# Will this change to a Trainium2 kernel pass its check?

The kernel runs 3 model parts in a row (pe, gru, lumina) on the 8 cores of one Trainium2 chip. It is written with Tile and Bass and kept as a source tree under src/, which a build step joins into one file. The check builds it, runs it in the instruction-level simulator with the race detector on, and compares the outputs with a reference. The source before the change passes.

## The change

~~~diff
--- a/src/common/softmax.py
+++ b/src/common/softmax.py
@@ -1,19 +1,17 @@
 from src.common.names import ACT, AXIS, P
 class Pass:
     def __init__(self, banks):
-        self.banks, self.count, self.written, self.read, self.before = banks, 0, {}, {}, None
+        self.banks, self.count, self.written, self.read = banks, 0, {}, {}
     def take(self, k):
         u = self.count
         self.count += 1
-        if u == 0 and self.before:
-            k.pe.after(*self.before)
         if u >= len(self.banks):
             k.pe.after(*self.read[u - len(self.banks)])
         return u, self.banks[u % len(self.banks)]
 def max_unit(k, ring, q, keys, k0, n, out):
     nc = k.nc
     u, bank = ring.take(k)
-    ps = k.sb.bank(bank, 2)
+    ps = k.sb.bank(bank, -(-n // 512))
     for at in range(0, n, 512):
         m = min(512, n - at)
         inst = nc.tensor.matmul(ps[:, at : at + m], lhsT=q, rhs=keys[:, k0 + at : k0 + at + m], start=True, stop=True)
--- a/src/pe/attention.py
+++ b/src/pe/attention.py
@@ -1,29 +1,39 @@
 from src.common import banks, softmax, tables
 from src.common.names import AXIS, P
 from src.pe.config import CHUNKS, SCALE, TILES
-PIECES = ((0, 640), (640, 640))
-BANKS_MAX, BANKS_SCORE, BANKS_OUT = banks.of("max")[::2], banks.of("score"), banks.of("out")
+PIECES = ((0, 512), (512, 768))
+BANKS_MAX, BANKS_SCORE, BANKS_OUT, BANKS_EARLY = banks.of("max")[::2], banks.of("score"), banks.of("out"), banks.of("tile")
 JOBS = [(j, h) for j in range(len(CHUNKS)) for h in range(2)]
 LEAD = 1
+EARLY = 2
 LATER = (1, 3)
 class State:
-    def __init__(self):
+    def __init__(self, k):
         self.max_ring, self.score_ring = softmax.Pass(BANKS_MAX), softmax.Pass(BANKS_SCORE)
+        self.early_ring = softmax.Pass(BANKS_EARLY)
         self.rows, self.scored, self.weighed, self.inverse, self.divided = {}, {}, {}, {}, {}
-def max_units(k, s, job):
+        self.first, self.maxes = [], []
+        for i, job in enumerate(JOBS):
+            first, second, finish = max_units(k, self, job, self.early_ring if i < EARLY else self.max_ring)
+            (self.first if i < EARLY else self.maxes).extend(first)
+            self.maxes += [*second, finish]
+    def early(self, k, count):
+        for _ in range(count):
+            self.first.pop(0)()
+def max_units(k, s, job, ring):
     sb, nc = k.sb, k.nc
     j, h = job
     _, _, t0, n, _, _ = CHUNKS[j]
     tiles = n // P
     def unit(t, i):
         k0, width = PIECES[i]
-        softmax.max_unit(k, s.max_ring, sb.pe_qa[:, h, t0 + t * P : t0 + (t + 1) * P], sb.pe_ka[:, h], k0, width, sb.pe_m2[:, h, t, i : i + 1])
+        softmax.max_unit(k, (ring, s.max_ring)[i], sb.pe_qa[:, h, t0 + t * P : t0 + (t + 1) * P], sb.pe_ka[:, h], k0, width, sb.pe_m2[:, h, t, i : i + 1])
     def finish():
         m = sb.pe_m1[:, h, 0:tiles]
         k.dve.after(*s.max_ring.read[s.max_ring.count - 1])
         mark = k.dve.mark(nc.vector.reduce_max(out=m, in_=sb.pe_m2[:, h, 0:tiles], axis=AXIS.X))
         s.rows[job] = softmax.max_rows(k, m, mark, tiles, s.max_ring, sb.pe_qa[64:65, h, t0 : t0 + n], k.dve)
-    return [lambda t=t, i=i: unit(t, i) for i in range(2) for t in range(tiles)] + [finish]
+    return [lambda t=t: unit(t, 0) for t in range(tiles)], [lambda t=t: unit(t, 1) for t in range(tiles)], finish
 def units_of(job):
     tiles = 512 // CHUNKS[job[0]][3]
     return [(job, t, tiles) for t in range(0, TILES, tiles)]
@@ -64,27 +74,22 @@
         k.pool.after(k.dve, s.divided[job])
         k.x.scatter(f"mix{j}", sb.pe_mixall[:, :, own : own + each], sb.pe_mix[:, :, own : own + each])
 def begin(k, p, n):
-    s = State()
-    s.maxes = [call for job in JOBS for call in max_units(k, s, job)]
-    for t in (0, 1):
-        p.turns[t, 1].hold(k.pe)
-    p.turns[0, 0].hold(k.pe)
+    for which in range(2):
+        p.turns[0, which].hold(k.pe)
     k.pe.after(k.pool, p.blank)
     k.pe.after(k.act, n.copied[TILES - 1])
-    early, s.max_ring = s.max_ring, softmax.Pass(BANKS_MAX[:1])
-    for _ in range(4):
-        s.maxes.pop(0)()
-    early.before, s.max_ring = s.max_ring.read[3], early
-    return s
+    return State(k)
 def run(k, p, s):
-    p.turns[2, 1].hold(k.pe)
+    for i in (1, 2):
+        p.turns[i, 1].hold(k.pe)
     for which in range(2):
         k.pe.after(k.act, p.raw[2, which])
+    k.pe.after(*s.early_ring.read[s.early_ring.count - 1])
     tables.use(k, tables.ATTENTION)
     maxes = s.maxes
     units = [unit for job in JOBS for unit in units_of(job)]
     later = {}
-    for _ in range(9 - 4):
+    for _ in range(5):
         maxes.pop(0)()
     p.rest()
     for _ in range(LEAD):
--- a/src/pe/first.py
+++ b/src/pe/first.py
@@ -22,6 +22,7 @@
     def fold(self):
         self.scaled, self.bias = project.fold(self.k, self.loads.qkv, self.loads.early)
     def ready(self, i):
+        self.k.pe.after(self.k.act, self.bias)
         self.k.pe.after(self.k.act, self.n.copied[min(4 * i + 3, TILES - 1)])
         self.k.pe.after(self.k.dve, self.scaled)
     def product(self, i, which):
@@ -36,8 +37,8 @@
         self.make = self.angles.spread(self.k, [(sb.pe_angn[:, a, c[0] : c[0] + c[1]], by_block(out, c)) for a, out in enumerate((sb.pe_cosT, sb.pe_sinT))])
     def table(self, i):
         self.tables[i] = self.make()
-    def rotate(self, i, which, bank=None):
-        project.turn(self.k, self.p, i, CHUNKS[i], self.tables[i], which, bank)
+    def rotate(self, i, which, bank=None, line=None):
+        project.turn(self.k, self.p, i, CHUNKS[i], self.tables[i], which, line or self.k.act, bank)
 def run(k, loads):
     f = First(k, loads)
     f.p.blank = blank(k)
@@ -49,51 +50,55 @@
         f.turn(t)
         f.stats(t + 2)
     f.scale(3)
-    f.fold()
     f.turn(3)
     f.stats(5)
     f.scale(4)
+    f.fold()
+    f.spread(0)
+    f.turn(4)
+    f.scale(5)
+    f.stats(6)
     f.ready(0)
     f.product(0, 1)
-    f.turn(4)
+    f.turn(5)
+    f.table(0)
     f.product(0, 0)
-    f.stats(6)
-    f.scale(5)
-    f.turn(5)
-    f.value_product(0)
     f.stats(7)
+    f.spread(1)
     f.scale(6)
     f.turn(6)
-    f.spread(0)
     f.stats(8)
     f.scale(7)
     f.turn(7)
-    f.table(0)
+    f.value_product(0)
+    f.table(1)
     f.stats(9)
-    f.spread(1)
+    f.spread(2)
     f.scale(8)
+    f.turn(8)
     f.ready(1)
     f.product(1, 1)
-    f.turn(8)
     f.scale(9)
+    f.turn(9)
+    f.rotate(0, 1)
+    f.rotate(0, 0, line=k.dve)
+    f.values(0)
     f.product(1, 0)
-    f.rotate(0, 1)
-    f.turn(9)
-    f.rotate(0, 0)
-    f.values(0)
-    f.value_product(1)
-    f.table(1)
-    f.spread(2)
+    f.table(2)
     f.rotate(1, 1)
+    s = attention.begin(k, f.p, f.n)
+    s.early(k, 2)
     f.ready(2)
     f.product(2, 1)
-    s = attention.begin(k, f.p, f.n)
+    s.early(k, 2)
+    f.rotate(2, 1)
     f.product(2, 0)
-    f.table(2)
+    s.early(k, 2)
+    f.value_product(1)
+    s.early(k, 2)
     f.rotate(1, 0)
     f.values(1)
     f.value_product(2)
-    f.rotate(2, 1)
     p = f.p
     k.norms, p.last, p.angles = f.n, f.marks[2], f.tables[2]
     def rest():
--- a/src/pe/layer.py
+++ b/src/pe/layer.py
@@ -17,7 +17,7 @@
     loads = Loads(k)
     load.x_tiles(k, loads.x)
     consts.load(k, loads.consts)
-    load.projection_weights(k, loads.qkv)
+    load.projection_weights(k, loads.qkv, loads.x[0])
     vectors.load_early(k, loads.early)
     load.angles(k, loads.angles)
     vectors.load_late(k, loads.late)
--- a/src/pe/load.py
+++ b/src/pe/load.py
@@ -13,7 +13,8 @@
     mine = x[bass.ds(k.pid, 1)]
     batch.load(nc.sync, sb.pe_xo[:, 0], mine[0:1, 0:8].squeeze(0))
     batch.load(nc.sync, sb.pe_xo[0:32, 1], mine[0:1, 8:10].squeeze(0))
-def projection_weights(k, batch):
+def projection_weights(k, batch, first):
+    first.done(k.act)
     for i, name in enumerate(("pe_w_q", "pe_w_k", "pe_w_v")):
         batch.load(k.nc.scalar, k.sb.w_qkv[:, i], k.ins[name][:, :].rearrange("(p k) n -> p k n", k=8))
 def output_weights(k):
--- a/src/pe/project.py
+++ b/src/pe/project.py
@@ -50,7 +50,7 @@
             at = t0 + t * P
             inst = nc.tensor.matmul(ps[:, t * P : (t + 1) * P], lhsT=sb.pe_hT[:, c, at : at + P], rhs=sb.w_qkv[:, 2, c], start=(c == 0), stop=(c == KC - 1))
     return k.pe.mark(inst)
-def turn(k, s, i, chunk, tables, which, bank=None):
+def turn(k, s, i, chunk, tables, which, line, bank=None):
     sb = k.sb
     _, _, t0, n, _, _ = chunk
     cols, dst = slice(t0, t0 + n), (sb.pe_qa, sb.pe_ka)[which]
@@ -59,7 +59,7 @@
     mark = rope.products(k, sb.pe_qb[:, i % 2, which, 0:n], (k.act, s.raw[i, which]), sb.pe_cosT[:, cols], sb.pe_sinT[:, cols], t1, t2, before.turned if before else None)
     if before:
         before.hold(k.pe)
-    outs = [(slice(0, 64), dst[0:64, 0, cols], k.act), (slice(64, 128), dst[0:64, 1, cols], k.act)]
+    outs = [(slice(0, 64), dst[0:64, 0, cols], line), (slice(64, 128), dst[0:64, 1, cols], line)]
     s.turns[i, which] = rope.add(k, mark, BANKS_TURN[which] if bank is None else bank, n, t1, t2, outs)
 def values(k, s, i, chunk, mark, bias):
     nc, sb = k.nc, k.sb
~~~

## Review

The diff raises the attention max units taken before attention.run from four to eight, adds an early ring on the "tile" banks for them, and reorders src/pe/first.py. Starting from the hunks of src/pe/first.py: what does each method of First wait for, and what stood in the old order of run?

~~~text
$ cat -n src/pe/first.py | sed -n '1,80p'
1	from src.common import banks, rope, tables
2	from src.pe import attention, norm, project
3	from src.pe.config import CHUNKS, TILES, by_block
4	IDLE = {0: 10, 1: 3, 2: 3, 3: 3}
5	def blank(k):
6	    nc, sb = k.nc, k.sb
7	    k.pool.chain(nc.gpsimd.memset(sb.pe_va[:, :, 64:192], 1.0))
8	    k.pool.chain(nc.gpsimd.memset(sb.pe_qa[64:128, :, :], 0.0))
9	    return k.pool.chain(nc.gpsimd.memset(sb.pe_ka[64:128, :, :], 1.0))
10	class First:
11	    def __init__(self, k, loads):
12	        self.k, self.loads, self.n, self.p = k, loads, norm.Norm(), project.Chunks()
13	        self.angles, self.marks, self.tables = rope.Tables(k.sb.pe_angx, project.BANK_SPARE), {}, {}
14	    def stats(self, *tiles):
15	        for t in tiles:
16	            norm.stats(self.k, self.n, t, self.loads.x[t])
17	            norm.rows(self.k, self.n, t)
18	    def scale(self, t):
19	        norm.scale(self.k, self.n, t)
20	    def turn(self, t):
21	        norm.turn(self.k, self.n, t, banks.of("tile"), project.BANK_SPARE, IDLE.get(t, 0))
22	    def fold(self):
23	        self.scaled, self.bias = project.fold(self.k, self.loads.qkv, self.loads.early)
24	    def ready(self, i):
25	        self.k.pe.after(self.k.act, self.n.copied[min(4 * i + 3, TILES - 1)])
26	        self.k.pe.after(self.k.dve, self.scaled)
27	    def product(self, i, which):
28	        project.product(self.k, self.p, i, CHUNKS[i], which)
29	    def value_product(self, i):
30	        self.marks[i] = project.value_product(self.k, self.p, i, CHUNKS[i])
31	    def values(self, i):
32	        project.values(self.k, self.p, i, CHUNKS[i], self.marks[i], self.bias)
33	    def spread(self, i):
34	        sb, c = self.k.sb, CHUNKS[i]
35	        self.loads.angles.done(self.k.pool)
36	        self.make = self.angles.spread(self.k, [(sb.pe_angn[:, a, c[0] : c[0] + c[1]], by_block(out, c)) for a, out in enumerate((sb.pe_cosT, sb.pe_sinT))])
37	    def table(self, i):
38	        self.tables[i] = self.make()
39	    def rotate(self, i, which, bank=None):
40	        project.turn(self.k, self.p, i, CHUNKS[i], self.tables[i], which, bank)
41	def run(k, loads):
42	    f = First(k, loads)
43	    f.p.blank = blank(k)
44	    tables.use(k, tables.GATES)
45	    loads.consts.done(k.pe)
46	    f.stats(0, 1)
47	    for t in range(3):
48	        f.scale(t)
49	        f.turn(t)
50	        f.stats(t + 2)
51	    f.scale(3)
52	    f.fold()
53	    f.turn(3)
54	    f.stats(5)
55	    f.scale(4)
56	    f.ready(0)
57	    f.product(0, 1)
58	    f.turn(4)
59	    f.product(0, 0)
60	    f.stats(6)
61	    f.scale(5)
62	    f.turn(5)
63	    f.value_product(0)
64	    f.stats(7)
65	    f.scale(6)
66	    f.turn(6)
67	    f.spread(0)
68	    f.stats(8)
69	    f.scale(7)
70	    f.turn(7)
71	    f.table(0)
72	    f.stats(9)
73	    f.spread(1)
74	    f.scale(8)
75	    f.ready(1)
76	    f.product(1, 1)
77	    f.turn(8)
78	    f.scale(9)
79	    f.product(1, 0)
80	    f.rotate(0, 1)
~~~

First.ready waits on ACT and DVE for PE, spread and table pass one make at a time, and line 13 gives the rope tables BANK_SPARE; the lines end at 80. Following project.product, project.turn and BANK_SPARE from those lines: which banks do they use, and what orders each evacuation, bias and overwrite?

~~~text
$ cat -n src/pe/project.py | sed -n '1,80p'
1	from src.common import banks, rope
2	from src.common.names import ACT, ALU, P
3	from src.pe.config import KC
4	BANK_Q, BANK_K, BANKS_TURN, BANK_V, BANK_SPARE = (banks.of(n) for n in ("q", "k", "pair", "v", "spare"))
5	def fold(k, weights, early):
6	    nc, sb = k.nc, k.sb
7	    weights.done(k.pe)
8	    early.done(k.pe)
9	    ps, pv = sb.bank(BANK_Q), sb.bank(BANK_K)[:, 0:P]
10	    for i in range(2):
11	        for c in range(KC):
12	            nc.tensor.matmul(ps[:, i : i + 1], lhsT=sb.w_qkv[:, i, c], rhs=sb.v_ba[:, c : c + 1], start=(c == 0), stop=False)
13	        inst = nc.tensor.matmul(ps[:, i : i + 1], lhsT=sb.v_bqkv[:, i], rhs=sb.k_ones[0:1, 0:1], start=False, stop=True)
14	    qk = k.pe.mark(inst)
15	    for c in range(KC):
16	        nc.tensor.matmul(pv, lhsT=sb.v_ba[:, c : c + 1].broadcast_to([P, P]), rhs=sb.w_qkv[:, 2, c], start=(c == 0), stop=False)
17	    v = k.pe.mark(nc.tensor.matmul(pv, lhsT=sb.k_ones[0:1, :], rhs=sb.v_bqkv[:, 2], start=False, stop=True))
18	    early.done(k.dve)
19	    gains = k.dve.mark(nc.vector.tensor_copy(sb.v_gaf[:, :], sb.v_ga[:, :]))
20	    k.dve.after(k.pe, qk)
21	    nc.vector.tensor_copy(sb.v_cqk[:, :], ps[:, 0:2])
22	    k.act.after(k.pe, v)
23	    bias = k.act.mark(nc.scalar.copy(sb.pe_cvb[:, :], pv))
24	    k.dve.after(k.pe, v)
25	    k.dve.after(k.dve, gains)
26	    for c in range(KC):
27	        inst = nc.vector.tensor_scalar_mul(sb.w_qkv[:, :, c], sb.w_qkv[:, :, c], sb.v_gaf[:, c : c + 1])
28	    return k.dve.mark(inst), bias
29	class Chunks:
30	    def __init__(self):
31	        self.raw, self.turns, self.values = {}, {}, {}
32	def product(k, s, i, chunk, which):
33	    nc, sb = k.nc, k.sb
34	    _, _, t0, n, _, _ = chunk
35	    ps = sb.bank((BANK_Q, BANK_K)[which])[:, 0:n]
36	    k.pe.after(k.act, s.raw.get((i - 1, which)))
37	    for c in range(KC):
38	        inst = nc.tensor.matmul(ps, lhsT=sb.w_qkv[:, which, c], rhs=sb.pe_hT[:, c, t0 : t0 + n], start=(c == 0), stop=(c == KC - 1))
39	    k.act.after(k.pe, k.pe.mark(inst))
40	    before = s.turns.get((i - 2, which))
41	    k.act.after(k.dve, before.raw if before else None)
42	    s.raw[i, which] = k.act.mark(nc.scalar.activation(out=sb.pe_qb[:, i % 2, which, 0:n], in_=ps, func=ACT.Identity, bias=sb.v_cqk[:, which : which + 1], scale=1.0))
43	def value_product(k, s, i, chunk):
44	    nc, sb = k.nc, k.sb
45	    _, _, t0, n, _, _ = chunk
46	    ps = sb.bank(BANK_V)[:, 0:n]
47	    k.pe.after(k.dve, s.values.get(i - 1))
48	    for t in range(n // P):
49	        for c in range(KC):
50	            at = t0 + t * P
51	            inst = nc.tensor.matmul(ps[:, t * P : (t + 1) * P], lhsT=sb.pe_hT[:, c, at : at + P], rhs=sb.w_qkv[:, 2, c], start=(c == 0), stop=(c == KC - 1))
52	    return k.pe.mark(inst)
53	def turn(k, s, i, chunk, tables, which, bank=None):
54	    sb = k.sb
55	    _, _, t0, n, _, _ = chunk
56	    cols, dst = slice(t0, t0 + n), (sb.pe_qa, sb.pe_ka)[which]
57	    k.dve.after(k.act, tables)
58	    before, t1, t2 = s.turns.get((i - 1, which)), sb.pe_t1[:, which, 0:n], sb.pe_t2[:, which, 0:n]
59	    mark = rope.products(k, sb.pe_qb[:, i % 2, which, 0:n], (k.act, s.raw[i, which]), sb.pe_cosT[:, cols], sb.pe_sinT[:, cols], t1, t2, before.turned if before else None)
60	    if before:
61	        before.hold(k.pe)
62	    outs = [(slice(0, 64), dst[0:64, 0, cols], k.act), (slice(64, 128), dst[0:64, 1, cols], k.act)]
63	    s.turns[i, which] = rope.add(k, mark, BANKS_TURN[which] if bank is None else bank, n, t1, t2, outs)
64	def values(k, s, i, chunk, mark, bias):
65	    nc, sb = k.nc, k.sb
66	    _, _, t0, n, _, _ = chunk
67	    ps = sb.bank(BANK_V)[:, 0:n].rearrange("p (t f) -> p t f", f=P)
68	    a, tiles = t0 // P, n // P
69	    k.dve.after(k.pe, mark)
70	    k.dve.after(k.act, bias)
71	    for h, at in ((0, 0), (1, 192)):
72	        add = sb.pe_cvb[:, 64 * h : 64 * h + 64].unsqueeze(1).broadcast_to([P, tiles, 64])
73	        inst = nc.vector.tensor_tensor(out=sb.pe_va[:, a : a + tiles, at : at + 64], in0=ps[:, :, 64 * h : 64 * h + 64], in1=add, op=ALU.add)
74	    s.values[i] = k.dve.mark(inst)
~~~

project.py writes Q, K, V, pair and spare banks; fold's bias copy on ACT reads BANK_K (lines 9, 23), and the new ready waits for that mark, while old turn(3) stood after fold. Following banks.of from lines 4 and the diff: which numbers do tile, q, k, pair, v, spare, max, score and out hold?

~~~text
$ grep -rnE . src/common/banks.py
1:from src.common.stages import STAGES
2:ROWS = (
3:    ("tile", (0, 1), "start", "qkv", ()),
4:    ("q", (2,), "start", "qkv", ()),
5:    ("k", (3,), "start", "qkv", ()),
6:    ("pair", (4, 5), "start", "qkv", ()),
7:    ("v", (6,), "start", "qkv", ()),
8:    ("spare", (7,), "start", "qkv", ()),
9:    ("max", (0, 1, 2, 3), "qkv", "att", ("tile", "q", "k")),
10:    ("score", (4, 5), "att", "att", ()),
11:    ("out", (6, 7), "att", "att", ()),
12:    ("own", (2, 3), "wo", "wo", ()),
13:    ("wo", (0, 1, 2, 3), "wo", "wo", ("own",)),
14:    ("norm", (4, 5), "wo", "wo", ()),
15:    ("mod", (7,), "wo", "up", ()),
16:    ("warm_wo", (6,), "wo", "wo", ()),
17:    ("up", (0, 1, 2, 3, 6, 7, 4, 5), "up", "up", ("mod",)),
18:    ("down", (0, 1, 2, 3), "down", "down", ()),
19:    ("rows0", (4, 7), "gru_out", "gru_out", ()),
20:    ("gate_rx", (0, 1), "gru", "gru", ()),
21:    ("gate_z", (2, 3), "gru", "gru", ()),
22:    ("gate_h", (4,), "gru", "gru", ()),
23:    ("state", (5, 6), "down", "gru", ()),
24:    ("warm_gru", (7,), "gru", "gru", ()),
25:    ("shift", (7, 3), "gru", "gru", ("gate_z", "warm_gru")),
26:    ("angles", (1,), "gru", "gru", ("gate_rx",)),
27:    ("late", (1, 3), "gru", "gru_out", ("gate_rx", "gate_z", "shift", "angles")),
28:    ("norm_x", (0, 2), "gru_out", "l_in", ()),
29:    ("rows1_late", (5,), "gru_out", "l_in", ()),
30:    ("warm_in", (3,), "l_in", "l_in", ()),
31:    ("pack", (0, 1, 2), "l_qkv", "l_qkv", ()),
32:    ("mean", (3, 4, 5), "l_qkv", "l_qkv", ()),
33:    ("l_v", (6, 7), "l_qkv", "l_qkv", ()),
34:    ("l_score", (0, 1, 2), "l_att", "l_att", ()),
35:    ("l_max", (3, 4, 5), "l_att", "l_att", ()),
36:    ("l_out", (3, 4, 5), "l_att", "l_att", ("l_max",)),
37:    ("l_row", (6, 7), "l_att", "l_att", ()),
38:    ("warm_att", (7,), "l_att", "l_att", ("l_row",)),
39:    ("early", (7,), "l_att", "l_att", ("l_row", "warm_att")),
40:    ("part", (0, 1, 2, 6), "l_wo", "l_wo", ()),
(62 lines in all)
~~~

From norm.scale and norm.turn, called in src/pe/first.py lines 19 and 21: which engines copy the turned tiles, out of which bank, and what does the copied mark cover once the max units reuse the tile banks?

~~~text
$ cat -n src/pe/norm.py | sed -n '1,80p'
1	from src.common import consts
2	from src.common.warm import warm
3	from src.common.names import ALU
4	from src.pe.config import CHUNKS, EPS, KC
5	class Norm:
6	    def __init__(self):
7	        self.stats, self.roots, self.rows, self.turned, self.copied = {}, {}, {}, {}, {}
8	def stats(k, s, t, x_batch):
9	    nc, sb, slot = k.nc, k.sb, t % 3
10	    x = sb.pe_x[:, t]
11	    x_batch.done(k.dve)
12	    nc.vector.bn_stats(sb.v_st[:, slot, 0], x[:, 0:512])
13	    m = k.dve.mark(nc.vector.bn_stats(sb.v_st[:, slot, 1], x[:, 512:1024]))
14	    k.dve.after(k.dve, m)
15	    s.stats[t] = k.dve.mark(nc.vector.bn_aggr(sb.v_mv[:, slot], sb.v_st[:, slot].rearrange("p a b -> p (a b)")))
16	def rows(k, s, t):
17	    nc, sb, slot = k.nc, k.sb, t % 3
18	    rs = sb.v_rs[:, slot : slot + 1]
19	    k.pool.after(k.dve, s.stats[t])
20	    k.pool.chain(nc.gpsimd.tensor_scalar_add(rs, sb.v_mv[:, slot, 1:2], EPS))
21	    s.roots[t] = k.pool.mark(consts.inverse_root(k, rs, 1))
22	def scale(k, s, t):
23	    nc, sb, slot = k.nc, k.sb, t % 3
24	    k.dve.after(k.pool, s.roots[t])
25	    k.dve.after(k.dve, s.stats[t])
26	    k.dve.after(k.pe, s.turned.get(t - 4))
27	    s.rows[t] = k.dve.mark(
28	        nc.vector.tensor_scalar(out=sb.pe_hn[:, t % 4], in0=sb.pe_x[:, t], scalar1=sb.v_mv[:, slot, 0:1], scalar2=sb.v_rs[:, slot : slot + 1], op0=ALU.subtract, op1=ALU.mult)
29	    )
30	def turn(k, s, t, banks, spare, idle):
31	    nc, sb, bank = k.nc, k.sb, banks[t % 2]
32	    ps = sb.bank_bf(bank).rearrange("p (k t) -> p k t", k=KC)
33	    warm(k, spare, idle)
34	    k.pe.after(k.dve, s.rows[t])
35	    k.pe.after(k.act, s.copied.get(t - 2))
36	    for c in range(KC):
37	        inst = nc.tensor.transpose(ps[:, c], sb.pe_hn[:, t % 4, c:1024:KC], sb.k_ident[:, :])
38	    s.turned[t] = k.pe.mark(inst)
39	    first, blocks, at, n, _, _ = CHUNKS[min(t // 4, 2)]
40	    dst = sb.pe_hT[:, :, at : at + n].rearrange("p k (c i b) -> p k i c b", c=8, i=blocks)[:, :, t - first]
41	    k.act.after(k.pe, s.turned[t])
42	    s.copied[t] = k.act.mark(nc.scalar.copy(dst, ps.rearrange("p k (c b) -> p k c b", b=16)))
~~~

From the diff hunk of src/common/softmax.py: which engine reads each max unit, what does ring.read hold, and how does max_rows use the ring's banks and the semaphores?

~~~text
$ cat -n src/common/softmax.py | sed -n '1,75p'
1	from src.common.names import ACT, AXIS, P
2	class Pass:
3	    def __init__(self, banks):
4	        self.banks, self.count, self.written, self.read, self.before = banks, 0, {}, {}, None
5	    def take(self, k):
6	        u = self.count
7	        self.count += 1
8	        if u == 0 and self.before:
9	            k.pe.after(*self.before)
10	        if u >= len(self.banks):
11	            k.pe.after(*self.read[u - len(self.banks)])
12	        return u, self.banks[u % len(self.banks)]
13	def max_unit(k, ring, q, keys, k0, n, out):
14	    nc = k.nc
15	    u, bank = ring.take(k)
16	    ps = k.sb.bank(bank, 2)
17	    for at in range(0, n, 512):
18	        m = min(512, n - at)
19	        inst = nc.tensor.matmul(ps[:, at : at + m], lhsT=q, rhs=keys[:, k0 + at : k0 + at + m], start=True, stop=True)
20	    ring.written[u] = k.pe.mark(inst)
21	    k.dve.after(k.pe, ring.written[u])
22	    ring.read[u] = (k.dve, k.dve.mark(nc.vector.reduce_max(out=out, in_=ps[:, 0:n], axis=AXIS.X)))
23	def max_rows(k, m, mark, count, ring, q_row, copier):
24	    nc = k.nc
25	    u, bank = ring.take(k)
26	    ps = k.sb.bank(bank)[64:65, 0 : count * P]
27	    k.pe.after(k.dve, mark)
28	    for i in range(count):
29	        inst = nc.tensor.matmul(ps[:, i * P : (i + 1) * P], lhsT=m[:, i : i + 1], rhs=k.sb.k_minus[:, :], start=True, stop=True)
30	    ring.written[u] = k.pe.mark(inst)
31	    copier.after(k.pe, ring.written[u])
32	    copy = nc.scalar.copy if copier is k.act else nc.vector.tensor_copy
33	    ring.read[u] = (copier, copier.mark(copy(q_row, ps)))
34	    return ring.read[u][1]
35	def score_unit(k, ring, q, keys, n, scale, probs, probs_free):
36	    nc = k.nc
37	    u, bank = ring.take(k)
38	    ps = k.sb.bank(bank)[:, 0 : len(keys) * n].rearrange("p (t n) -> p t n", n=n)
39	    for t, tile in enumerate(keys):
40	        inst = nc.tensor.matmul(ps[:, t], lhsT=tile, rhs=q, start=True, stop=True)
41	    ring.written[u] = k.pe.mark(inst)
42	    k.act.after(k.pe, ring.written[u])
43	    k.act.after(*probs_free)
44	    ring.read[u] = (k.act, k.act.mark(nc.scalar.activation(out=probs, in_=ps, func=ACT.Exp, scale=scale)))
45	    return ring.read[u][1]
46	def value_unit(k, out, values, probs, probs_mark, first, last):
47	    k.pe.after(k.act, probs_mark)
48	    return k.pe.mark(k.nc.tensor.matmul(out, lhsT=values, rhs=probs, start=first, stop=last))
49	def halves(odd):
50	    return (slice(64, 128), slice(0, 64)) if odd else (slice(0, 64), slice(64, 128))
51	def log(k, out, sums):
52	    return k.nc.scalar.activation(out=out, in_=sums, func=ACT.Ln)
53	def inverse(k, out, logs):
54	    return k.nc.scalar.activation(out=out, in_=logs, func=ACT.Exp, scale=-1.0)
~~~

From the diff hunks of src/pe/attention.py: in which order does begin take units, which banks do the score and output units use, and which waits stand before them?

~~~text
$ cat -n src/pe/attention.py | sed -n '1,80p'
1	from src.common import banks, softmax, tables
2	from src.common.names import AXIS, P
3	from src.pe.config import CHUNKS, SCALE, TILES
4	PIECES = ((0, 640), (640, 640))
5	BANKS_MAX, BANKS_SCORE, BANKS_OUT = banks.of("max")[::2], banks.of("score"), banks.of("out")
6	JOBS = [(j, h) for j in range(len(CHUNKS)) for h in range(2)]
7	LEAD = 1
8	LATER = (1, 3)
9	class State:
10	    def __init__(self):
11	        self.max_ring, self.score_ring = softmax.Pass(BANKS_MAX), softmax.Pass(BANKS_SCORE)
12	        self.rows, self.scored, self.weighed, self.inverse, self.divided = {}, {}, {}, {}, {}
13	def max_units(k, s, job):
14	    sb, nc = k.sb, k.nc
15	    j, h = job
16	    _, _, t0, n, _, _ = CHUNKS[j]
17	    tiles = n // P
18	    def unit(t, i):
19	        k0, width = PIECES[i]
20	        softmax.max_unit(k, s.max_ring, sb.pe_qa[:, h, t0 + t * P : t0 + (t + 1) * P], sb.pe_ka[:, h], k0, width, sb.pe_m2[:, h, t, i : i + 1])
21	    def finish():
22	        m = sb.pe_m1[:, h, 0:tiles]
23	        k.dve.after(*s.max_ring.read[s.max_ring.count - 1])
24	        mark = k.dve.mark(nc.vector.reduce_max(out=m, in_=sb.pe_m2[:, h, 0:tiles], axis=AXIS.X))
25	        s.rows[job] = softmax.max_rows(k, m, mark, tiles, s.max_ring, sb.pe_qa[64:65, h, t0 : t0 + n], k.dve)
26	    return [lambda t=t, i=i: unit(t, i) for i in range(2) for t in range(tiles)] + [finish]
27	def units_of(job):
28	    tiles = 512 // CHUNKS[job[0]][3]
29	    return [(job, t, tiles) for t in range(0, TILES, tiles)]
30	def score(k, s, job, t, tiles):
31	    sb, (j, h) = k.sb, job
32	    _, _, t0, n, _, _ = CHUNKS[j]
33	    probs = (sb.pe_PT0, sb.pe_PT1)[h]
34	    if t == 0:
35	        k.pe.after(k.dve, s.rows[job])
36	    free = (k.pe, s.weighed.get((j - 1, h, t + tiles - 1)))
37	    keys = [sb.pe_ka[:, h, u * P : (u + 1) * P] for u in range(t, t + tiles)]
38	    s.scored[job, t] = softmax.score_unit(k, s.score_ring, sb.pe_qa[:, h, t0 : t0 + n], keys, n, SCALE, probs[:, t : t + tiles, 0:n], free)
39	def value(k, s, job, t, tiles):
40	    sb, (j, h) = k.sb, job
41	    n = CHUNKS[j][3]
42	    probs = (sb.pe_PT0, sb.pe_PT1)[h]
43	    if t == 0:
44	        k.pe.after(k.dve, s.divided.get((j - 1, h)))
45	    for u in range(t, t + tiles):
46	        s.weighed[j, h, u] = softmax.value_unit(k, sb.bank(BANKS_OUT[h])[:, 0:n], sb.pe_va[:, u, h * P : h * P + P], probs[:, u, 0:n], s.scored[job, t], u == 0, u == TILES - 1)
47	def invert(k, s, job):
48	    sb, (j, h) = k.sb, job
49	    n = CHUNKS[j][3]
50	    mine, sums = softmax.halves(h == 1)
51	    k.act.after(k.pe, s.weighed[j, h, TILES - 1])
52	    k.act.after(k.dve, s.divided.get((j - 1, h)))
53	    k.act.chain(softmax.log(k, sb.pe_ln[mine, 0:n], sb.bank(BANKS_OUT[h])[sums, 0:n]))
54	    s.inverse[job] = k.act.mark(softmax.inverse(k, sb.pe_rl[mine, 0:n], sb.pe_ln[mine, 0:n]))
55	def divide(k, s, job):
56	    sb, (j, h) = k.sb, job
57	    _, _, _, n, each, own = CHUNKS[j]
58	    mine = softmax.halves(h == 1)[0]
59	    src = sb.bank(BANKS_OUT[h])[mine, 0:n].rearrange("p (c w) -> p c w", w=each)
60	    rec = sb.pe_rl[mine, 0:n].rearrange("p (c w) -> p c w", w=each)
61	    k.dve.after(k.act, s.inverse[job])
62	    s.divided[job] = k.dve.mark(k.nc.vector.tensor_mul(sb.pe_mix[mine, :, own : own + each], src, rec))
63	    if h == 1:
64	        k.pool.after(k.dve, s.divided[job])
65	        k.x.scatter(f"mix{j}", sb.pe_mixall[:, :, own : own + each], sb.pe_mix[:, :, own : own + each])
66	def begin(k, p, n):
67	    s = State()
68	    s.maxes = [call for job in JOBS for call in max_units(k, s, job)]
69	    for t in (0, 1):
70	        p.turns[t, 1].hold(k.pe)
71	    p.turns[0, 0].hold(k.pe)
72	    k.pe.after(k.pool, p.blank)
73	    k.pe.after(k.act, n.copied[TILES - 1])
74	    early, s.max_ring = s.max_ring, softmax.Pass(BANKS_MAX[:1])
75	    for _ in range(4):
76	        s.maxes.pop(0)()
77	    early.before, s.max_ring = s.max_ring.read[3], early
78	    return s
79	def run(k, p, s):
80	    p.turns[2, 1].hold(k.pe)
~~~

tile holds banks 0 and 1, max uses 0-1 and 2-3, pair 4-5, spare 7; early units write one bank each after copied[9], and run waits for the last early DVE read before piece 1. From rope.add and hold in src/pe/project.py lines 59-63: what do turned, raw and hold name when line is DVE, and who guards the angle tiles?

~~~text
$ cat -n src/common/rope.py | sed -n '1,80p'
1	from src.common.names import P
2	class Tables:
3	    def __init__(self, wide, bank):
4	        self.wide, self.bank, self.turned, self.copied = wide, bank, 0, 0
5	    def add(self, k, jobs):
6	        self.spread(k, jobs)()
7	    def spread(self, k, jobs):
8	        nc, sb = k.nc, k.sb
9	        k.pool.after(k.pe, self.turned)
10	        for i, (angles, _) in enumerate(jobs):
11	            n = angles.shape[1]
12	            for h in range(2):
13	                src = angles.unsqueeze(3).broadcast_to([P, n, 32, 2])
14	                spread = k.pool.mark(nc.gpsimd.tensor_copy(self.wide[:, 4 * i : 4 * i + n, h], src))
15	        return lambda: self.turn(k, jobs, spread)
16	    def turn(self, k, jobs, spread):
17	        nc, sb = k.nc, k.sb
18	        k.pe.after(k.pool, spread)
19	        k.pe.after(k.act, self.copied)
20	        ps = sb.bank_bf(self.bank)
21	        for i, (angles, _) in enumerate(jobs):
22	            for t in range(angles.shape[1]):
23	                src = self.wide[:, 4 * i + t].rearrange("p h i two -> p (h i two)")
24	                inst = nc.tensor.transpose(ps[:, (4 * i + t) * P : (4 * i + t + 1) * P], src, sb.k_ident[:, :])
25	        self.turned = k.pe.mark(inst)
26	        k.act.after(k.pe, self.turned)
27	        for i, (angles, out) in enumerate(jobs):
28	            cols = ps[:, 4 * i * P : (4 * i + angles.shape[1]) * P]
29	            self.copied = k.act.mark(nc.scalar.copy(out, cols.rearrange("p (t c b) -> p t c b", c=8, b=16)))
30	        return self.copied
31	class Turn:
32	    def __init__(self, raw, turned, read):
33	        self.raw, self.turned, self.read = raw, turned, read
34	    def hold(self, line):
35	        for pair in self.read:
36	            line.after(*pair)
37	def products(k, raw, raw_mark, cos, sin, t1, t2, free):
38	    k.dve.after(*raw_mark)
39	    k.dve.after(k.pe, free)
40	    k.nc.vector.tensor_mul(t1, raw, cos)
41	    return k.dve.mark(k.nc.vector.tensor_mul(t2, raw, sin))
42	def add(k, mark, bank, n, t1, t2, outs):
43	    nc, sb = k.nc, k.sb
44	    ps = sb.bank(bank)[:, 0:n]
45	    k.pe.after(k.dve, mark)
46	    nc.tensor.matmul(ps, lhsT=sb.k_ident[:, :], rhs=t1, start=True, stop=False)
47	    turned = k.pe.mark(nc.tensor.matmul(ps, lhsT=sb.k_turn[:, :], rhs=t2, start=False, stop=True))
48	    read = []
49	    for rows, dst, line in outs:
50	        line.after(k.pe, turned)
51	        read.append((line, line.mark((nc.scalar.copy if line is k.act else nc.vector.tensor_copy)(dst, ps[rows]))))
52	    return Turn(mark, turned, read)
~~~

norm.turn shows ACT copies tile banks under copied, and softmax reads max units on DVE. From first.done(k.act) in the diff and loads.x[t] in src/pe/first.py line 16: where are done, after, mark, chain and load defined, so that semaphore counts can be read?

~~~text
$ grep -rnE 'def (done|after|mark|chain|load|hold|bank|x_tiles|projection_weights)\(|class |projection_weights|loads\.x|\bmax_unit\(|Pass\(|\.before\b' src
src/main.py:11:class Kern:
src/pe/first.py:10:class First:
src/pe/first.py:16:            norm.stats(self.k, self.n, t, self.loads.x[t])
src/pe/norm.py:5:class Norm:
src/pe/layer.py:10:class Loads:
src/pe/layer.py:18:    load.x_tiles(k, loads.x)
src/pe/layer.py:20:    load.projection_weights(k, loads.qkv)
src/pe/layer.py:28:    loads.x[TILES - 1].done(k.sp)
src/pe/layer.py:62:    gru_layer.prefetch(k, lumina_load.projection_weights(k))
src/pe/mlp.py:49:class RowsOf:
src/pe/project.py:29:class Chunks:
src/pe/attention.py:9:class State:
src/pe/attention.py:11:        self.max_ring, self.score_ring = softmax.Pass(BANKS_MAX), softmax.Pass(BANKS_SCORE)
src/pe/attention.py:20:        softmax.max_unit(k, s.max_ring, sb.pe_qa[:, h, t0 + t * P : t0 + (t + 1) * P], sb.pe_ka[:, h], k0, width, sb.pe_m2[:, h, t, i : i + 1])
src/pe/attention.py:74:    early, s.max_ring = s.max_ring, softmax.Pass(BANKS_MAX[:1])
src/pe/attention.py:77:    early.before, s.max_ring = s.max_ring.read[3], early
src/pe/load.py:4:def x_tiles(k, batches):
src/pe/load.py:16:def projection_weights(k, batch):
src/gru/output.py:4:class Output:
src/gru/layer.py:16:class Entry:
src/gru/layer.py:35:class Early:
src/gru/steps.py:8:class Steps:
src/common/arena.py:16:class Arena:
src/common/arena.py:31:    def bank(self, first, count=1):
src/common/lines.py:1:class Line:
src/common/lines.py:7:    def mark(self, inst):
src/common/lines.py:11:    def chain(self, inst):
src/common/lines.py:15:    def after(self, line, value):
src/common/lines.py:19:class Batch:
src/common/lines.py:22:    def load(self, engine, out, in_):
src/common/lines.py:26:    def done(self, line):
src/common/stream.py:2:class Stream:
src/common/results.py:2:class Rows:
src/common/consts.py:20:def load(k, batch):
src/common/rope.py:2:class Tables:
src/common/rope.py:31:class Turn:
src/common/rope.py:34:    def hold(self, line):
src/common/exchange.py:1:class Exchange:
src/common/softmax.py:2:class Pass:
src/common/softmax.py:4:        self.banks, self.count, self.written, self.read, self.before = banks, 0, {}, {}, None
(50 lines in all)
~~~

rope.add marks each copy on its own line, and hold waits on both, so a DVE copy is held too; Tables guards wide by turned and bank 7 by copied. From Line and Batch in that grep: how do after, mark and done count, and can done on ACT be met by other increments?

~~~text
$ cat -n src/common/lines.py | sed -n '1,40p'
1	class Line:
2	    def __init__(self, tc, engine, name):
3	        self.e, self.name = engine, name
4	        self.sem = tc.alloc_semaphore(f"line_{name}")
5	        self.n = 0
6	        self.seen = {}
7	    def mark(self, inst):
8	        inst.then_inc(self.sem, 1)
9	        self.n += 1
10	        return self.n
11	    def chain(self, inst):
12	        value = self.mark(inst)
13	        self.after(self, value)
14	        return value
15	    def after(self, line, value):
16	        if value and self.seen.get(line.name, 0) < value:
17	            self.e.wait_ge(line.sem, value)
18	            self.seen[line.name] = value
19	class Batch:
20	    def __init__(self, tc, name):
21	        self.name, self.sem, self.n = name, tc.alloc_semaphore(f"batch_{name}"), 0
22	    def load(self, engine, out, in_):
23	        engine.dma_start(out=out, in_=in_).then_inc(self.sem, 16)
24	        self.n += 16
25	        return self
26	    def done(self, line):
27	        if line.seen.get(self.name, 0) < self.n:
28	            line.e.wait_ge(self.sem, self.n)
29	            line.seen[self.name] = self.n
~~~

The earlier output of src/pe/attention.py ended at line 80, inside run. From the run hunk: what follows the holds, which positions in maxes does later rely on, and where do the first Q and K reads of chunks 1 and 2 wait?

~~~text
$ cat -n src/pe/attention.py | sed -n '79,130p'
79	def run(k, p, s):
80	    p.turns[2, 1].hold(k.pe)
81	    for which in range(2):
82	        k.pe.after(k.act, p.raw[2, which])
83	    tables.use(k, tables.ATTENTION)
84	    maxes = s.maxes
85	    units = [unit for job in JOBS for unit in units_of(job)]
86	    later = {}
87	    for _ in range(9 - 4):
88	        maxes.pop(0)()
89	    p.rest()
90	    for _ in range(LEAD):
91	        maxes.pop(0)()
92	    for i in range(len(units) + 2 + LATER[-1]):
93	        if i < len(units):
94	            score(k, s, *units[i])
95	        if maxes:
96	            maxes.pop(0)()
97	        if 2 <= i < len(units) + 2:
98	            job, t, tiles = units[i - 2]
99	            k.pe.after(k.dve, p.values[2] if t + tiles > 8 else None)
100	            value(k, s, job, t, tiles)
101	            if t + tiles == TILES:
102	                later[i + LATER[0]] = lambda job=job: invert(k, s, job)
103	                later[i + LATER[1]] = lambda job=job: divide(k, s, job)
104	        if i in later:
105	            later[i]()
106	    return s
~~~

The first.py output stopped at line 80, inside run. From rest in the diff hunk: where do the rotates of chunk 2 and the moved rotate(1, 0) stand?

~~~text
$ cat -n src/pe/first.py | sed -n '80,120p'
80	    f.rotate(0, 1)
81	    f.turn(9)
82	    f.rotate(0, 0)
83	    f.values(0)
84	    f.value_product(1)
85	    f.table(1)
86	    f.spread(2)
87	    f.rotate(1, 1)
88	    f.ready(2)
89	    f.product(2, 1)
90	    s = attention.begin(k, f.p, f.n)
91	    f.product(2, 0)
92	    f.table(2)
93	    f.rotate(1, 0)
94	    f.values(1)
95	    f.value_product(2)
96	    f.rotate(2, 1)
97	    p = f.p
98	    k.norms, p.last, p.angles = f.n, f.marks[2], f.tables[2]
99	    def rest():
100	        k.pe.after(k.act, k.act.n)
101	        f.rotate(2, 0, project.BANK_SPARE)
102	        f.values(2)
103	    p.rest = rest
104	    return p, s
~~~

Line marks are monotonic and done waits for the Batch count; rest waits for every ACT mark so far, and later is keyed on the loop index i plus 1 or 3; the load files were not shown. From loads.x, max_unit, k.norms and p.last: which Batch objects receive x tiles, who calls max_unit or Pass, and who uses p.last, p.angles and norms?

~~~text
$ grep -rnE 'Batch\(|batches|loads\.(x|qkv)|p\.(last|angles)\b|\.norms\b|max_unit\(|softmax\.Pass\(|\.before\b|attention\.(begin|run)\(|PIECES|return .*(psum|bank)|sb\.(pe_m2|w_qkv)\b' src
src/main.py:19:        self.up_done, self.wo_done, self.down_done, self.cols, self.mod, self.norms, self.send_free = {}, 0, 0, 0, 0, None, 0
src/pe/first.py:16:            norm.stats(self.k, self.n, t, self.loads.x[t])
src/pe/first.py:23:        self.scaled, self.bias = project.fold(self.k, self.loads.qkv, self.loads.early)
src/pe/first.py:90:    s = attention.begin(k, f.p, f.n)
src/pe/first.py:98:    k.norms, p.last, p.angles = f.n, f.marks[2], f.tables[2]
src/pe/layer.py:13:        self.early, self.late, self.consts, self.qkv = (Batch(tc, n) for n in ("early", "late", "consts", "qkv"))
src/pe/layer.py:14:        self.angles, self.own = Batch(tc, "angles"), Batch(tc, "own")
src/pe/layer.py:15:        self.x = [Batch(tc, f"x{t}") for t in range(TILES)]
src/pe/layer.py:18:    load.x_tiles(k, loads.x)
src/pe/layer.py:20:    load.projection_weights(k, loads.qkv)
src/pe/layer.py:28:    loads.x[TILES - 1].done(k.sp)
src/pe/layer.py:35:    attention.run(k, projected, s)
src/pe/project.py:12:            nc.tensor.matmul(ps[:, i : i + 1], lhsT=sb.w_qkv[:, i, c], rhs=sb.v_ba[:, c : c + 1], start=(c == 0), stop=False)
src/pe/project.py:16:        nc.tensor.matmul(pv, lhsT=sb.v_ba[:, c : c + 1].broadcast_to([P, P]), rhs=sb.w_qkv[:, 2, c], start=(c == 0), stop=False)
src/pe/project.py:27:        inst = nc.vector.tensor_scalar_mul(sb.w_qkv[:, :, c], sb.w_qkv[:, :, c], sb.v_gaf[:, c : c + 1])
src/pe/project.py:38:        inst = nc.tensor.matmul(ps, lhsT=sb.w_qkv[:, which, c], rhs=sb.pe_hT[:, c, t0 : t0 + n], start=(c == 0), stop=(c == KC - 1))
src/pe/project.py:51:            inst = nc.tensor.matmul(ps[:, t * P : (t + 1) * P], lhsT=sb.pe_hT[:, c, at : at + P], rhs=sb.w_qkv[:, 2, c], start=(c == 0), stop=(c == KC - 1))
src/pe/attention.py:4:PIECES = ((0, 640), (640, 640))
src/pe/attention.py:11:        self.max_ring, self.score_ring = softmax.Pass(BANKS_MAX), softmax.Pass(BANKS_SCORE)
src/pe/attention.py:19:        k0, width = PIECES[i]
src/pe/attention.py:20:        softmax.max_unit(k, s.max_ring, sb.pe_qa[:, h, t0 + t * P : t0 + (t + 1) * P], sb.pe_ka[:, h], k0, width, sb.pe_m2[:, h, t, i : i + 1])
src/pe/attention.py:24:        mark = k.dve.mark(nc.vector.reduce_max(out=m, in_=sb.pe_m2[:, h, 0:tiles], axis=AXIS.X))
src/pe/attention.py:74:    early, s.max_ring = s.max_ring, softmax.Pass(BANKS_MAX[:1])
src/pe/attention.py:77:    early.before, s.max_ring = s.max_ring.read[3], early
src/pe/load.py:4:def x_tiles(k, batches):
src/pe/load.py:6:        batches[t].load(k.nc.sync, k.sb.pe_x[:, t], k.ins["pe_x"][t * 128 : (t + 1) * 128, :])
src/pe/load.py:18:        batch.load(k.nc.scalar, k.sb.w_qkv[:, i], k.ins[name][:, :].rearrange("(p k) n -> p k n", k=8))
src/gru/output.py:35:        return self.k.nc.tensor.matmul(self.banks[i][:, m], lhsT=lhs, rhs=rhs, start=False, stop=c == KC - 1, skip_group_check=True)
src/gru/layer.py:11:    batch = Batch(k.tc, "gru_small")
src/gru/layer.py:48:        return k.act, output.rows(k, k.sb.g_yT[:, :, :], (k.act, self.kept), banks.of("rows1_early"), k.sb.g_y1[:, 0], k.act)
src/common/arena.py:30:        return [*(self._whole[n][tuple(slice(None) for _ in shapes[n])] for n in names), self._psum[:, :]]
src/common/arena.py:32:        return self._psum[:, first * BANK : (first + count) * BANK]
src/common/arena.py:34:        return self.bank(first, count).bitcast(BF)
src/common/banks.py:62:    return banks[0] if len(banks) == 1 else banks
src/common/softmax.py:4:        self.banks, self.count, self.written, self.read, self.before = banks, 0, {}, {}, None
src/common/softmax.py:8:        if u == 0 and self.before:
src/common/softmax.py:9:            k.pe.after(*self.before)
src/common/softmax.py:12:        return u, self.banks[u % len(self.banks)]
src/common/softmax.py:13:def max_unit(k, ring, q, keys, k0, n, out):
src/lumina/layer.py:16:    mixed = attention.run(k, turns, v, early.make)
(43 lines in all)
~~~

The grep showed a Batch per x tile, loaded on sync, and max_unit called in src/pe/attention.py line 20; it showed p.last, p.angles and k.norms set in src/pe/first.py line 98, and no src/ reader of p.last or p.angles by those names. The output kept 40 of 43 lines, so its list is incomplete.

## Verdict

1. The change reorders the projection, puts DVE on rotate(0, 0), and runs eight first max pieces (512 keys) early on banks 0 and 1.
2. fold's bias copy reads BANK_K on ACT (project.py:23). Old copied[3] followed it on ACT; now fold follows turn(3), so copied[3] does not cover it. The added wait in ready does, before product(0, 1). DVE's read of BANK_Q precedes scaled.
3. Early units: begin waits for copied[9], the blank, and both holds of chunk 0; hold carries the DVE line (rope.py:34-36, 51). Keys 0-511 and chunk 0 queries suffice.
4. Piece 1 spans two banks: run waits for the last early DVE read (banks 0-1) and raw[2] on ACT (banks 2-3), and holds turns[1, 1] and turns[2, 1].
5. finish waits for the last max_ring read, later on DVE than the early writes of pe_m2.
6. values(2) reads bank 6 on DVE in rest. The third max unit after rest waits for the first one's later DVE read (softmax.py:10-11) before the first value unit, as max_ring has then served five takes.
7. Norm slots: each scale(t) precedes stats(t + 3) and follows turn(t - 4). Tables: each table precedes the next spread.
8. x[0] has its own semaphore, loaded on sync (load.py:6, layer.py:15), so ACT cannot block its source. Waits name marks already issued. No hazard examined stays open; the kernel likely passes.

Forecast: passes.

## The check

~~~text
tile_stack_pe_gru_lumina.py: 47 modules, 2041 lines
Relative error of output 0 in the simulator: 2.944e-03
Relative error of output 1 in the simulator: 4.073e-03
Relative error of output 2 in the simulator: 4.553e-03
1 passed
~~~

## What the pass rests on

The changed kernel passed, which matches the answer. In the lines read, the bias wait of First.ready is the wait whose removal leaves PE no later ACT mark before product(0, 1): turn(4) waits for copied[2], which precedes the bias copy, and scaled is a DVE mark. Does removing that one line raise the race detector on BANK_K?

The wait of PE for self.bias in First.ready guards BANK_K: ACT copies the folded value bias out of it into pe_cvb (src/pe/project.py line 23), and product(0, 1) writes the same bank from its first matmul. fold now follows turn(3), so copied[3] precedes the bias mark on ACT, and scaled is a DVE mark that depends on PE's mark v, not on ACT's copy. Without the wait nothing orders that read before the product's write, which should be a data race on PSUM bank 3.

~~~diff
--- a/src/pe/first.py
+++ b/src/pe/first.py
@@ -22,7 +22,6 @@
     def fold(self):
         self.scaled, self.bias = project.fold(self.k, self.loads.qkv, self.loads.early)
     def ready(self, i):
-        self.k.pe.after(self.k.act, self.bias)
         self.k.pe.after(self.k.act, self.n.copied[min(4 * i + 3, TILES - 1)])
         self.k.pe.after(self.k.dve, self.scaled)
     def product(self, i, which):
~~~

The build should succeed and the race detector should stop the run, likely with a RaceCondition between ACT's read of PSUM bank 3 in fold and PE's matmul write in product(0, 1).

~~~text
tile_stack_pe_gru_lumina.py: 47 modules, 2040 lines
E   concourse.bass_interp.WorkerRaceCondition: Worker process crashed during simulation: 1 (exit code 1), 2 (exit code 1), 3 (exit code 1), 4 (exit code 1), 5 (exit code 1), 6 (exit code 1), 7 (exit code 1), 8 (exit code 1)
E   Worker 1 raised bass_rust.PsumBankConflict: PSUM bank conflict (core 0): PE WRITE(psum_banks) and the earlier Activation READ(psum_banks) both use PSUM bank 3, partitions 0-31, and nothing orders them: the earlier instruction is Activation instruction #15 and engine PE is only synchronized with Activation instructions through #14. Two engines may not access one 2048-byte PSUM bank within the same 32-partition quadrant at the same time, reads included and whether or not their bytes overlap (here partitions 0-127 on Activation and 0-127 on PE): the bank is one single-ported RAM per partition and the hardware does not arbitrate. On trn2 the NEFF runs to completion and NRT reports TRAINIUM_NC_ERROR_TYPE_PSUM_COLLISION (NRT_EXEC_COMPLETED_WITH_ERR, code 1004), a colliding read can return corrupted data and a colliding Activation or DVE write is mostly dropped; measured for every pairing of a PE write, an Activation read or write and a DVE read or write in one block, clean across quadrants and across banks. Order the two with a semaphore wait, or put them on different banks. (neuron-cc
E   Prior Instruction I-479 : ACT TensorCopy wait:S[line_pe]>=6 out=[dt.float32@timed_kernel/pe_cvb_128_set:[[128, 128], [1, 128]]] in=[dt.float32@psum_banks_set+1536:[[4096, 128], [1, 128]]]  update:S[line_act]++1 layer=timed_kernel
E   Current Instruction I-520 :  PE Matmult wait:S[line_dve]>=19 out=[dt.float32@psum_banks_set+1536:[[4096, 128], [1, 512]]] in=[dt.bfloat16@timed_kernel/pe_hT_123_set:[[10240, 128], [1, 512]], dt.bfloat16@timed_kernel/w_qkv_117_set+1024:[[3072, 128], [1, 128]]] start_tensor_calc=True stop_tensor_calc=False tile_size=(128, 128) tile_position=(0, 0)  layer=timed_kernel
E   Prior READ AP: PhysicalAccessPattern(ap=[[4096, 128], [1, 128]], offset=1536, dtype=dt.float32, dynamic_ap_info=None, memref='psum_banks', memsetref='psum_banks_set', shape_register=None, bass_ap=None)
E   Current WRITE AP: PhysicalAccessPattern(ap=[[4096, 128], [1, 512]], offset=1536, dtype=dt.float32, dynamic_ap_info=None, memref='psum_banks', memsetref='psum_banks_set', shape_register=None, bass_ap=None)
E   Prior Instruction Traceback:
E     File "test_sim_stack_pe_gru_lumina.py", line 1161, in test_tile_stack_pe_gru_lumina
E       _rtest()
E     File "test_sim_stack_pe_gru_lumina.py", line 867, in test_tile_stack_pe_gru_lumina
E       _ret = tile_stack_pe_gru_lumina_kernel(tc, ins, outs)
E     File "src/main.py:36, in tile_stack_pe_gru_lumina_kernel
E       schedule__run(k)
E     File "src/schedule.py:15, in schedule__run
E       schedule__stages(k)
E     File "src/schedule.py:20, in schedule__stages
E       y, entry, angles = pe_layer__run(k)
E     File "src/pe/layer.py:31, in pe_layer__run
E       projected, s = pe_first__run(k, loads)
E     File "src/pe/first.py:55, in pe_first__run
E       f.fold()
E     File "src/pe/first.py:23, in fold
E       self.scaled, self.bias = pe_project__fold(self.k, self.loads.qkv, self.loads.early)
E     File "src/pe/project.py:23, in pe_project__fold
E       bias = k.act.mark(nc.scalar.copy(sb.pe_cvb[:, :], pv))
E   Current Instruction Traceback:
E     File "test_sim_stack_pe_gru_lumina.py", line 1161, in test_tile_stack_pe_gru_lumina
E       _rtest()
E     File "test_sim_stack_pe_gru_lumina.py", line 867, in test_tile_stack_pe_gru_lumina
E       _ret = tile_stack_pe_gru_lumina_kernel(tc, ins, outs)
E     File "src/main.py:36, in tile_stack_pe_gru_lumina_kernel
E       schedule__run(k)
E     File "src/schedule.py:15, in schedule__run
E       schedule__stages(k)
E     File "src/schedule.py:20, in schedule__stages
E       y, entry, angles = pe_layer__run(k)
E     File "src/pe/layer.py:31, in pe_layer__run
E       projected, s = pe_first__run(k, loads)
E     File "src/pe/first.py:61, in pe_first__run
E       f.product(0, 1)
...
E       pe_project__product(self.k, self.p, i, pe_config__CHUNKS[i], which)
E     File "src/pe/project.py:38, in pe_project__product
E       inst = nc.tensor.matmul(ps, lhsT=sb.w_qkv[:, which, c], rhs=sb.pe_hT[:, c, t0 : t0 + n], start=(c == 0), stop=(c == pe_config__KC - 1))
E   (The other workers' errors are in this exception's `raised`, and on stderr.)
1 failed
~~~

## Why

In src/pe/project.py, fold's value bias lies in PSUM bank 3 until ACT copies it into pe_cvb, and PE's product(0, 1) overwrites that bank. Before the change fold stood ahead of turn(3), so the wait of First.ready for copied[3] covered the copy. Now fold follows turn(3), and the added PE wait for self.bias covers it. Removing that line alone made the run fail on these two accesses: PE was synchronized with ACT through #14, and the copy is #15. The runs do not isolate the early max units, their holds or the moved rotates.

In these runs the overwrite of bank 3 by product(0, 1) held where PE first waited for an ACT mark at or after the bias copy, and failed where its ACT waits ended before that copy.

Read before the verdict: src/pe/first.py:1-80, src/pe/project.py:1-80, src/pe/norm.py:1-80, src/common/softmax.py:1-75, src/pe/attention.py:1-80, src/common/rope.py:1-80, src/common/lines.py:1-40, src/pe/attention.py:79-130, src/pe/first.py:80-120.
